# Will this change to a Trainium2 kernel pass its check?

The kernel runs 3 model parts in a row (commandr, nemotron, minicpmd) on the 8 cores of one Trainium2 chip. It is written with Tile and Bass and kept as a source tree under src/, which a build step joins into one file. The check builds it, runs it in the instruction-level simulator with the race detector on, and compares the outputs with a reference. The source before the change passes.

## The change

~~~diff
--- a/src/commandr/layer.py
+++ b/src/commandr/layer.py
@@ -65,7 +65,7 @@
         return exchange.fold_aside(k, y, k.arena.get("c.fold", [P, x.shape[1]], F32)[:], recv, x)
     ps = exchange.fold(k, bank, recv, [x])
     k.nc.scalar.copy(out=y, in_=ps[:])
-def hand_over(k, b, x_next, norm, filler):
+def hand_over(k, b, x_next, norm, filler, flip):
     pipe = gemm.Pipe(k, "c_out")
     pieces = [out.piece(k, b, pipe, j, (1, 2, 3)) for j in range(NEXT_OWN)]
     filler.add(out.piece(k, b, pipe, NEXT_OWN, (4, 5)))
@@ -107,6 +107,7 @@
         r.gather_rows(everyone, mine)
         add_up(k, b, 2, late)
         filler.fill(2)
+        flip()
     k.stream.release(everyone[0:1, 0:16])
 def last_buffers(b):
     i = NEXT_OWN % 2
--- a/src/commandr/plan.py
+++ b/src/commandr/plan.py
@@ -12,7 +12,7 @@
         ],
     ),
     **pack(LOW, [("c.hT", KT * TOKENS * 2, "start", "c.ffn")]),
-    **pack(LOW, [(f"c.{name}{i}", CORES * TOKENS * 2, "c.out0", "c.sum") for i in range(2) for name in ("part", "recv")]),
+    **pack(LOW, [(f"c.{name}{i}", CORES * TOKENS * 2, "c.out0", ("c.out0", "c.sum")[i]) for i in range(2) for name in ("part", "recv")]),
     **pack(
         LOW + 24,
         [
--- a/src/commandr/write.py
+++ b/src/commandr/write.py
@@ -1,20 +1,21 @@
 from src.commandr.config import D, OWN, TOKENS, TT
 from src.common import root, transpose
 from src.common.hw import BF, CORES, P
-def flips(k, b, banks):
-    b.ynat = k.arena.get("c.ynat", [P, TT, OWN, P], BF)
-    jobs = []
-    for tt in range(TT):
-        box = []
-        def start(tt=tt, box=box):
-            src = [b.yT[:, j, tt * P : (tt + 1) * P] for j in range(OWN)]
-            box.append(transpose.blocks(k, "yflip", banks[tt % len(banks)], src, P))
-        jobs.append((0.4, start, lambda tt=tt, box=box: k.nc.scalar.copy(out=b.ynat[:, tt, :, :], in_=box[0][:])))
-    return jobs
-def send(k, b):
-    b.full = k.nc.dram_tensor("c_full", [TOKENS, D], BF)
-    places = b.full[:, :].rearrange("(t p) (j r d) -> p t j r d", p=P, r=CORES, d=P)
-    root.send(k, b.full, lambda r: places[:, :, :, r, :], b.ynat[:])
-def save(k, b, out):
-    k.nc.sync.dma_start(out=out[:, :], in_=b.full[:, :], cond=k.root)
+class Part:
+    def __init__(self, k, b, first, end):
+        self.k, self.b, self.tiles = k, b, range(first, end)
+        self.cols = slice(first * D // OWN, end * D // OWN)
+        self.nat = k.arena.get("c.ynat", [P, TT, len(self.tiles), P], BF, part=TT * first * P * 2)
+    def flip(self, banks):
+        for tt in range(TT):
+            src = [self.b.yT[:, j, tt * P : (tt + 1) * P] for j in self.tiles]
+            ps = transpose.blocks(self.k, "yflip", banks[tt % len(banks)], src, P)
+            self.k.nc.scalar.copy(out=self.nat[:, tt, :, :], in_=ps[:])
+    def send(self):
+        n = (self.cols.stop - self.cols.start)
+        self.full = self.k.nc.dram_tensor(f"c_full{self.tiles[0]}", [TOKENS, n], BF)
+        places = self.full[:, :].rearrange("(t p) (j r d) -> p t j r d", p=P, r=CORES, d=P)
+        root.send(self.k, self.full, lambda r: places[:, :, :, r, :], self.nat[:])
+    def save(self, out):
+        self.k.nc.sync.dma_start(out=out[:, self.cols], in_=self.full[:, :], cond=self.k.root)
 
--- a/src/minicpmd/ffn.py
+++ b/src/minicpmd/ffn.py
@@ -1,23 +1,26 @@
 from src.common import gated, gemm
 from src.common.hw import BF, F32, P
 from src.minicpmd.config import B, FF, FT, KT, LAST
-from src.minicpmd.loads import BLOCKS
+from src.minicpmd.loads import FFN_STEP
 def prepare(k, b):
     b.hid = k.arena.get("m.hid", [P, FT, B], BF)
     k.nc.gpsimd.memset(b.hid[0:LAST, FT - 1, :], 0.0)
 def weight(k, part, t, m):
     at = min(m * P, FF - P)
-    c = next(c for c, cols in BLOCKS if c <= at < c + cols)
-    half = KT // 2
-    return k.stream[f"m.{part}.{c}.{t // half * half}"][:, t % half, at - c : at - c + P]
+    return k.stream[f"m.{part}.{t // FFN_STEP * FFN_STEP}"][:, t % FFN_STEP, at : at + P]
 def hidden(k, b, h, banks):
     nc = k.nc
     both = []
     for part, bank in zip(("gate", "up"), banks):
         ps = k.arena.bank("m" + part, [P, FT, B], F32, bank)
-        for m in range(FT):
-            gemm.accumulate(k, ps[:, m, :], [(weight(k, part, t, m), h[:, t, :]) for t in range(KT)])
-        k.stream.free(*(f"m.{part}.{c}.{i}" for c, _ in BLOCKS for i in (0, KT // 2)))
+        for t in range(KT):
+            for m in range(FT):
+                nc.tensor.matmul(
+                    ps[:, m, :], lhsT=weight(k, part, t, m), rhs=h[:, t, :],
+                    start=t + m == 0, stop=t == KT - 1 and m == FT - 1, skip_group_check=True,
+                )
+            if (t + 1) % FFN_STEP == 0:
+                k.stream.free(f"m.{part}.{t + 1 - FFN_STEP}")
         both.append(ps)
     gate, up = both
     t = k.arena.get("m.gate", [P, FT, B], F32)
--- a/src/minicpmd/loads.py
+++ b/src/minicpmd/loads.py
@@ -2,7 +2,7 @@
 from src.common.stream import Load, in_runs, rows_by_tile
 from src.minicpmd.config import D, FF, FT, HC, KT, LAT, LT, NOPE, OK, OT, QD, ROPE, ST
 STEP = KT // 10
-BLOCKS = [(0, 256), (256, 256), (512, 288)]
+FFN_STEP = 2
 Q_COLS, KV_COLS = HC * QD, LAT + ROPE
 def queries(k):
     w_q, w_kv = k.ins["minicpmd_w_q"], k.ins["minicpmd_w_kv"]
@@ -33,10 +33,9 @@
 def ffn(k):
     res = []
     for part in ("gate", "up"):
-        for c, cols in BLOCKS:
-            src = k.ins[f"minicpmd_w_{part}"][:, c : c + cols]
-            aside = part == "up" and c == BLOCKS[-1][0]
-            res += [Load(f"m.{part}.{c}.{i}", [P, KT // 2, cols], rows_by_tile(src, i, i + KT // 2), aside=aside) for i in (0, KT // 2)]
+        for i in range(0, KT, FFN_STEP):
+            src = rows_by_tile(k.ins[f"minicpmd_w_{part}"], i, i + FFN_STEP)
+            res.append(Load(f"m.{part}.{i}", [P, FFN_STEP, FF], src, aside=part == "up" and i >= KT // 2))
     w = k.ins["minicpmd_w_down"]
     for m in range(FT):
         first = min(m * P, FF - P)
--- a/src/nemotron/layer.py
+++ b/src/nemotron/layer.py
@@ -29,7 +29,7 @@
     b.own0 = k.arena.get("n.own0", [P, OWN * TOKENS], BF)
     mine = bass.ds(k.vector_pid * (OWN * TOKENS), OWN * TOKENS)
     k.nc.vector.tensor_copy(out=b.own0[:], in_=x.rearrange("p t n -> p (t n)")[:, mine])
-def attend(k, b, opened):
+def attend(k, b, half, opened):
     get = k.arena.get
     b.qraw = get("n.qraw", [P, HEADS, TOKENS], BF)
     b.kraw = get("n.kraw", [P, TOKENS], BF)
@@ -45,7 +45,7 @@
     soft = get("n.soft", [P, 2, 2, HEADS], F32)
     b.soft = soft[:].rearrange("p u a h -> p u a h")
     b.mixT = get("n.mixT", [P, HEADS, TOKENS], BF)
-    qkv.project(k, b, (0, 1, 2))
+    qkv.project(k, b, (0, 1, 2), half)
     r = opened()
     qkv.rotate(k, b, (3, 6, 7))
     qkv.turn_values(k, b, 2)
@@ -103,6 +103,6 @@
     k.nc.vector.tensor_tensor(out=b.next[:], in0=ps[:].rearrange("p (j t) -> p j t", t=NEXT), in1=b.own1[:, :, 0:NEXT], op=ALU.add)
     r.gather(x_next, b.next[:].rearrange("p j t -> p (j t)"))
     r.close()
-    fill(3)
+    fill(9)
     k.nc.gpsimd.tensor_copy(out=b.yT[:, :, 0:NEXT], in_=b.next[:])
 
--- a/src/nemotron/loads.py
+++ b/src/nemotron/loads.py
@@ -1,24 +1,21 @@
 from src.common.hw import P
 from src.common.stream import Load, rows_by_tile
 from src.nemotron.config import D, HEADS, KT, OWN, UP, UT
-UP_COLS = 3 * P
+UP_STEP = 2
 OUT_COLS = 384
 def qkv(k):
     res = []
     for part, cols in (("q", HEADS * P), ("k", P), ("v", P)):
         for i in range(0, KT, KT // 2):
-            res.append(Load(f"n.{part}.{i}", [P, KT // 2, cols], rows_by_tile(k.ins[f"nemotron_w_{part}"], i, i + KT // 2)))
+            src = rows_by_tile(k.ins[f"nemotron_w_{part}"], i, i + KT // 2)
+            res.append(Load(f"n.{part}.{i}", [P, KT // 2, cols], src, aside=part != "q"))
     return res
 def proj(k):
     w = k.ins["nemotron_w_o"]
     return [Load(f"n.o.{i}", [P, KT // 2, OWN * P], rows_by_tile(w, i, i + KT // 2)) for i in range(0, KT, KT // 2)]
 def up(k):
     w = k.ins["nemotron_w_up"]
-    res = []
-    for i in range(0, KT, KT // 2):
-        for c in range(0, UP, UP_COLS):
-            res.append(Load(f"n.up.{c}.{i}", [P, KT // 2, UP_COLS], rows_by_tile(w[:, c : c + UP_COLS], i, i + KT // 2)))
-    return res
+    return [Load(f"n.up.{i}", [P, UP_STEP, UP], rows_by_tile(w, i, i + UP_STEP)) for i in range(0, KT, UP_STEP)]
 def down(k):
     w = k.ins["nemotron_w_down"]
     return [Load(f"n.down.{c}", [P, UT, OUT_COLS], rows_by_tile(w[:, c : c + OUT_COLS], 0, UT)) for c in range(0, D, OUT_COLS)]
--- a/src/nemotron/mlp.py
+++ b/src/nemotron/mlp.py
@@ -1,10 +1,9 @@
 from src.common import gemm
 from src.common.hw import ACT, ALU, CORES, F32, P
-from src.nemotron.config import GROUPS, HEADS, KT, LATE, NEXT, OWN, TOKENS, UP, UT
-from src.nemotron.loads import OUT_COLS, UP_COLS
+from src.nemotron.config import GROUPS, HEADS, KT, LATE, NEXT, OWN, TOKENS, UT
+from src.nemotron.loads import OUT_COLS, UP_STEP
 def up(k, b, banks):
     nc = k.nc
-    half = KT // 2
     sums, early, late, hid, hid2 = (k.tc.alloc_semaphore(f"n_{s}") for s in ("sums", "early", "late", "hid", "hid2"))
     two = [slice(m, min(m + 2, UT)) for m in range(0, UT, 2)]
     tiles = [k.arena.bank("nup", [P, ms.stop - ms.start, TOKENS], F32, bank) for ms, bank in zip(two, banks)]
@@ -14,10 +13,9 @@
             h, place = b.h[kt]
             for ms, ps in zip(two, tiles):
                 for i, m in enumerate(range(ms.start, ms.stop)):
-                    c, o = m * P // UP_COLS, m * P % UP_COLS
                     last = kt == KT - 1 and m == ms.stop - 1
                     res = nc.tensor.matmul(
-                        ps[:, i, :], lhsT=w[c][:, kt % half, o : o + P], rhs=h[:, place, :],
+                        ps[:, i, :], lhsT=w[kt // UP_STEP][:, kt % UP_STEP, m * P : (m + 1) * P], rhs=h[:, place, :],
                         start=kt == 0 and i == 0, stop=last, skip_group_check=True,
                     )
         res.then_inc(sums, 1)
@@ -35,18 +33,16 @@
         square(b.hidB).then_inc(hid2, 1)
     for first, after in GROUPS:
         kts = range(first, after)
-        names = [f"n.up.{c}.{first // half * half}" for c in range(0, UP, UP_COLS)]
-        w = [k.stream[name] for name in names]
+        w = {step: k.stream[f"n.up.{step * UP_STEP}"] for step in {kt // UP_STEP: 0 for kt in kts}}
         end = kts[-1] == KT - 1
-        done = {(sums, 1): [b.h[first][0][:]] + [x[:] for x in w] + ([] if end else whole)}
+        done = {(sums, 1): [b.h[first][0][:]] + [x[:] for x in w.values()] + ([] if end else whole)}
         if end:
             done |= {(early, len(two)): [], (late, len(two)): whole, (hid, 1): [b.hidA[:]], (hid2, 1): [b.hidB[:]]}
         with k.tc.tile_critical(name="up", done=done):
             multiply(kts, w)
             if end:
                 activate()
-        if kts[-1] % half == half - 1:
-            k.stream.free(*names)
+        k.stream.free(*(f"n.up.{kt - UP_STEP + 1}" for kt in kts if (kt + 1) % UP_STEP == 0))
 def operands(k, name, tile, moving):
     c, o = tile * P // OUT_COLS * OUT_COLS, tile * P % OUT_COLS
     w = k.stream[f"n.{name}.{c}"]
--- a/src/nemotron/plan.py
+++ b/src/nemotron/plan.py
@@ -29,9 +29,10 @@
             ("n.rtmp", 2 * TOKENS * 4, "c.out1", "n.attn"),
         ],
     ),
-    **pack(LOW, [("n.x1", WIDE, "n.qkv", "n.norm2")]),
+    **pack(LOW, [("n.x1", WIDE, "n.attn", "n.norm2")]),
     **pack(LOW + 9, [("aside", 24 * KB, "n.norm2", "m.q")]),
-    **pack(LOW + 33, [("n.h", WIDE, "n.norm1", "n.qkv")]),
+    **pack(LOW, [("n.h", WIDE, "n.norm1", "n.qkv")]),
+    **pack(LOW + 33, [("aside0", 9 * KB, "c.out0", "n.qkv")]),
     **pack(LOW + 33, [("n.h2", WIDE, "n.norm2", "n.up")]),
     **pack(LOW + 33, [("n.partB", KT * LATE * 2, "n.down", "n.sum")]),
     **pack(LOW + 54, [("n.own0", ROWS * 2, "c.out0", "n.proj")]),
--- a/src/nemotron/qkv.py
+++ b/src/nemotron/qkv.py
@@ -4,7 +4,7 @@
 HALF = KT // 2
 def weight(k, part, kt, cols):
     return k.stream[f"n.{part}.{kt // HALF * HALF}"][:, kt % HALF, cols]
-def project(k, b, banks):
+def project(k, b, banks, middle):
     nc = k.nc
     low = k.arena.bank("nq", [P, 2, TOKENS], F32, banks[0])
     high = k.arena.bank("nqk", [P, 2, TOKENS], F32, banks[1])
@@ -19,6 +19,8 @@
         if kt % HALF == HALF - 1:
             k.stream.free(*(f"n.{part}.{kt // HALF * HALF}" for part in "qkv"))
             k.stream.hold()
+        if kt == HALF - 1:
+            middle()
     nc.vector.tensor_copy(out=b.kraw[:], in_=high[:, 0, :])
     nc.scalar.copy(out=b.vraw[:], in_=val[:])
     nc.vector.tensor_copy(out=b.qraw[:, 2, :], in_=high[:, 1, :])
--- a/src/schedule.py
+++ b/src/schedule.py
@@ -1,6 +1,8 @@
 from contextlib import ExitStack
 from src import setup
 from src.commandr import layer as commandr
+from src.commandr.config import NEXT_OWN
+from src.commandr.config import OWN as C_OWN
 from src.commandr import write as c_write
 from src.common import norms
 from src.common.hw import BF, CORES, P
@@ -22,12 +24,15 @@
         minicpmd.turn_constants(k, m, 7)
     commandr.project(k, c, constants)
     commandr.feed(k, c)
+    k.stream.open_aside("aside0")
     norms.tables(k)
     n.x0 = k.arena.get("n.x0", [P, OWN, CORES, TOKENS], BF)
     norm = nemotron.column_norm(k, 0)
-    commandr.hand_over(k, c, n.x0, norm, k.filler)
+    c.parts = [c_write.Part(k, c, first, end) for first, end in ((0, NEXT_OWN), (NEXT_OWN, C_OWN))]
+    commandr.hand_over(k, c, n.x0, norm, k.filler, lambda: c.parts[0].flip((3, 2, 1)))
     return norm
 def second_layer(k, c, n, m, norm):
+    c.parts[0].send()
     x = n.x0[:].rearrange("p j r t -> p (j r) t")
     nemotron.normalize(k, n, x, norm, "a", 1)
     nemotron.take_own(k, n, x)
@@ -37,9 +42,9 @@
         r.scatter(recv, part)
     def turn_first_output():
         commandr.add_up(k, c, 3, commandr.ALL, 6)
-        run_jobs(c_write.flips(k, c, (3, 4)))
+        c.parts[1].flip((3, 4, 7))
     norm = nemotron.column_norm(k, 5)
-    r = nemotron.attend(k, n, lambda: nemotron.open_middle(k, n, norm, recv))
+    r = nemotron.attend(k, n, lambda: c.parts[0].save(k.outs[0]), lambda: nemotron.open_middle(k, n, norm, recv))
     nemotron.middle(k, n, r, norm, last_tiles, turn_first_output)
     m.x = k.arena.get("m.x", [P, CORES, OWN * NEXT], BF)
     r = nemotron.open_hand_over(k, n, m.x[:])
@@ -55,11 +60,11 @@
         if s == 0:
             k.filler.drain()
             n_write.scatter(k, n)
-            c_write.send(k, c)
+            c.parts[1].send()
             k.stream.open_aside("aside2")
             k.stream.open_aside("aside3")
         if s == SEQ - 1:
-            c_write.save(k, c, k.outs[0])
+            c.parts[1].save(k.outs[0])
         if s < SEQ:
             run_jobs(cache.flips(k, m, s, (6, 7)))
     def turn_second_output():
~~~

## Review

The change moves n.h to LOW, starts the planned life of n.x1 there later, adds a plan entry called aside0, and splits the first output into two parts. Hazards so far: n.h and n.x1 now both at LOW, aside0 at LOW + 33. src/schedule.py opens aside0 in the change. How does src/common/stream.py size its ring, choose a load for an aside, open it and free it?

~~~text
$ cat -n src/common/stream.py | sed -n '1,80p'
1	from src.common.hw import BF, F32, P, width
2	class Load:
3	    def __init__(self, name, shape, source=None, parts=None, begin=None, aside=False):
4	        self.name, self.shape = name, shape
5	        self.aside = aside
6	        self.parts = parts or [(lambda tile: tile[:], source)]
7	        self.begin = begin
8	    @property
9	    def bytes(self):
10	        n = width(BF)
11	        for s in self.shape[1:]:
12	            n *= s
13	        return n
14	LANES = {"sync": 16, "scalar": 3, "gpsimd": 6}
15	class Stream:
16	    def __init__(self, k, base, size):
17	        self.k, self.base, self.size = k, base, size
18	        self.queue = []
19	        self.aside = []
20	        self.live = {}
21	        self.sems = {e: [k.tc.alloc_semaphore(f"load_{e}{i}") for i in range(n)] for e, n in LANES.items()}
22	        self.ration = None
23	        self.gates = {t: k.arena.get(f"k.gate{width(t)}", [1, 16], t) for t in (BF, F32)}
24	    def start(self, tile, parts, engine):
25	        sems = self.sems[engine]
26	        sem = sems.pop(0)
27	        sems.append(sem)
28	        with self.k.tc.tile_critical(name="load", done={(sem, 16 * len(parts)): [tile[:]]}):
29	            for out, source in parts:
30	                getattr(self.k.nc, engine).dma_start(out=out, in_=source).then_inc(sem, 16)
31	    def push(self, loads):
32	        self.queue += loads
33	        self.pump()
34	    def free(self, *names):
35	        for name in names:
36	            del self.live[name]
37	        self.pump()
38	    def hold(self):
39	        self.ration = 0
40	    def release(self, arrival, ration=None):
41	        self.ration = ration
42	        self.k.nc.sync.dma_start(out=self.gates[arrival.dtype][:], in_=arrival)
43	        self.pump()
44	    def open_aside(self, name):
45	        at, size, _, _ = self.k.arena.plan[name]
46	        self.aside.append((at - self.base, at - self.base + size))
47	    def room(self, load, nbytes):
48	        for i, (at, end) in enumerate(self.aside if load.aside else ()):
49	            if at + nbytes <= end:
50	                self.aside[i] = (at + nbytes, end)
51	                return at
52	        gaps, at = [], 0
53	        for first, end in sorted((first, end) for first, end, _ in self.live.values() if first >= 0) + [(self.size, 0)]:
54	            gaps.append((first - at, at))
55	            at = end
56	        return min((gap for gap in gaps if gap[0] >= nbytes), default=(0, None))[1]
57	    def pump(self):
58	        while self.queue and self.ration != 0:
59	            load = self.queue[0]
60	            nbytes = -(-load.bytes // 32) * 32
61	            at = self.room(load, nbytes)
62	            if at is None:
63	                return
64	            self.queue.pop(0)
65	            if self.ration:
66	                self.ration -= 1
67	            tile = self.k.arena.at(load.name, load.shape, BF, self.base + at)
68	            self.live[load.name] = (at, at + nbytes, tile)
69	            if load.begin:
70	                load.begin(tile)
71	                continue
72	            self.start(tile, [(store(tile), source) for store, source in load.parts], "sync")
73	    def __getitem__(self, name):
74	        assert name in self.live, f"{name} is not loaded; the ring holds {sorted(self.live)}"
75	        return self.live[name][2]
76	RUN = 512
77	def in_runs(source):
78	    n = source.shape[1]
79	    cut = lambda x, i: x[:, i : min(n, i + RUN)]
80	    return [(lambda tile, i=i: cut(tile, i), cut(source, i)) for i in range(0, n, RUN)]
~~~

stream.py lines 44 to 51 keep an aside as a shrinking range used only by loads marked aside; LANES gives sync 16 semaphores (line 14). Open hazards: remote writes into n.x1 over n.h, lane reuse with more loads. Where do n.h, n.x1 and the Round for n.x1 come into being in src/nemotron/layer.py, relative to the projection?

~~~text
$ cat -n src/nemotron/layer.py | sed -n '1,80p'
1	from types import SimpleNamespace
2	from concourse import bass
3	from src.common import exchange, norms, rope
4	from src.common.exchange import Round
5	from src.common.hw import ALU, BF, CORES, F32, P
6	from src.common.vectors import Vectors
7	from src.nemotron import attention, mlp, qkv
8	from src.nemotron.config import D, EPS, GROUPS, HEADS, LATE, NEXT, OWN, TOKENS, TT, UT
9	def spread(tile):
10	    return [tile[:, 0:32], tile[:, 32:64]]
11	def constants(k):
12	    b = SimpleNamespace()
13	    b.vectors = Vectors(k, "n", {v: k.ins[f"nemotron_{v}"] for v in ("g_a", "b_a", "g_m", "b_m")})
14	    b.angles = rope.Angles(k, "n", {n: k.ins[f"nemotron_{n}"] for n in ("cos", "sin")}, TOKENS, spread, "gpsimd", (1.0, 0.0))
15	    return b
16	def turn_constants(k, b, banks):
17	    b.columns = b.vectors.turn(banks[0])
18	    b.cos, b.sin = b.angles.turn(banks[1:])
19	def column_norm(k, bank):
20	    return norms.ColumnNorm(k, "n", OWN, TOKENS, bank)
21	def normalize(k, b, x, norm, which, bank):
22	    name, size = {"a": "n.h", "m": "n.h2"}[which], TOKENS * 2
23	    groups = [k.arena.get(name, [P, end - first, TOKENS], BF, part=first * size) for first, end in GROUPS]
24	    b.h = [(g, t - first) for g, (first, end) in zip(groups, GROUPS) for t in range(first, end)]
25	    mean, rstd = (k.arena.get(f"n.{v}", [P, TOKENS], F32)[:] for v in ("mean", "rstd"))
26	    norm.finish(bank, mean, rstd, D, EPS)
27	    norms.column_scale(k, x, groups, mean, rstd, b.columns[f"g_{which}"], b.columns[f"b_{which}"])
28	def take_own(k, b, x):
29	    b.own0 = k.arena.get("n.own0", [P, OWN * TOKENS], BF)
30	    mine = bass.ds(k.vector_pid * (OWN * TOKENS), OWN * TOKENS)
31	    k.nc.vector.tensor_copy(out=b.own0[:], in_=x.rearrange("p t n -> p (t n)")[:, mine])
32	def attend(k, b, opened):
33	    get = k.arena.get
34	    b.qraw = get("n.qraw", [P, HEADS, TOKENS], BF)
35	    b.kraw = get("n.kraw", [P, TOKENS], BF)
36	    b.qT = get("n.qT", [P, HEADS, TOKENS], BF)
37	    b.kT = get("n.kT", [P, TOKENS], BF)
38	    b.v = get("n.v", [P, TT, P], BF)
39	    b.vraw = get("n.vraw", [P, TOKENS], BF)
40	    b.pA = get("n.pA", [P, HEADS, P], BF)
41	    b.pB = get("n.pB", [P, HEADS, TOKENS], BF)
42	    b.pTA = get("n.pTA", [P, HEADS, TOKENS], BF)
43	    b.pTB = get("n.pTB", [P, HEADS, TOKENS - P], BF)
44	    b.rtmp = get("n.rtmp", [P, 2, TOKENS], F32)
45	    soft = get("n.soft", [P, 2, 2, HEADS], F32)
46	    b.soft = soft[:].rearrange("p u a h -> p u a h")
47	    b.mixT = get("n.mixT", [P, HEADS, TOKENS], BF)
48	    qkv.project(k, b, (0, 1, 2))
49	    r = opened()
50	    qkv.rotate(k, b, (3, 6, 7))
51	    qkv.turn_values(k, b, 2)
52	    attention.run(k, b, ((0, 2), (6, 7), 0))
53	    return r
54	def open_middle(k, b, norm, more):
55	    get = k.arena.get
56	    b.mixed = get("n.mixed", [P, CORES, HEADS, TOKENS], BF)
57	    b.x1 = get("n.x1", [P, CORES, OWN, TOKENS], BF)
58	    b.rows = norm.rows_buffers()
59	    return Round(k, [b.mixed[:], b.x1[:], b.rows[1], more], 5).open()
60	def middle(k, b, r, norm, first, last):
61	    get = k.arena.get
62	    b.own1 = get("n.own1", [P, OWN, TOKENS], F32)
63	    send = get("n.send", [P, OWN, TOKENS], BF)
64	    mine, everyone = b.rows
65	    r.gather(b.mixed[:].rearrange("p r g t -> p r (g t)"), b.mixT[:].rearrange("p g t -> p (g t)"))
66	    first(r)
67	    k.stream.release(b.mixed[0:1, CORES - 1, 0, 0:16], 2)
68	    for j in range(OWN):
69	        ps = mlp.project(k, b, j, j % 2)
70	        k.nc.vector.tensor_tensor(out=b.own1[:, j, :], in0=ps[:], in1=b.own0[:, j * TOKENS : (j + 1) * TOKENS], op=ALU.add)
71	        k.nc.scalar.copy(out=send[:, j, :], in_=b.own1[:, j, :])
72	        if j:
73	            norm.sum()
74	        norm.square(send[:, j, :])
75	        if j:
76	            part = slice(0, 2) if j == 1 else slice(2, 3)
77	            r.gather(b.x1[:, :, part, :], send[:, part, :])
78	    norm.sum()
79	    norm.rows()
80	    r.gather_rows(everyone, mine)
~~~

In src/nemotron/layer.py open_middle (lines 54 to 59) declares n.x1 for its Round after the projection is issued. In which order does src/schedule.py run the rounds, the asides, the flips, the send and the save before the change?

~~~text
$ cat -n src/schedule.py | sed -n '1,76p'
1	from contextlib import ExitStack
2	from src import setup
3	from src.commandr import layer as commandr
4	from src.commandr import write as c_write
5	from src.common import norms
6	from src.common.hw import BF, CORES, P
7	from src.minicpmd import cache
8	from src.minicpmd import layer as minicpmd
9	from src.minicpmd import queries
10	from src.minicpmd.config import SEQ
11	from src.nemotron import layer as nemotron
12	from src.nemotron import mlp as n_mlp
13	from src.nemotron import write as n_write
14	from src.nemotron.config import NEXT, OWN, TOKENS
15	def run_jobs(jobs):
16	    for _, start, finish in jobs:
17	        start()
18	        finish()
19	def first_layer(k, c, n, m):
20	    def constants():
21	        nemotron.turn_constants(k, n, (7, 5, 6))
22	        minicpmd.turn_constants(k, m, 7)
23	    commandr.project(k, c, constants)
24	    commandr.feed(k, c)
25	    norms.tables(k)
26	    n.x0 = k.arena.get("n.x0", [P, OWN, CORES, TOKENS], BF)
27	    norm = nemotron.column_norm(k, 0)
28	    commandr.hand_over(k, c, n.x0, norm, k.filler)
29	    return norm
30	def second_layer(k, c, n, m, norm):
31	    x = n.x0[:].rearrange("p j r t -> p (j r) t")
32	    nemotron.normalize(k, n, x, norm, "a", 1)
33	    nemotron.take_own(k, n, x)
34	    recv, part = commandr.last_buffers(c)
35	    def last_tiles(r):
36	        k.filler.drain()
37	        r.scatter(recv, part)
38	    def turn_first_output():
39	        commandr.add_up(k, c, 3, commandr.ALL, 6)
40	        run_jobs(c_write.flips(k, c, (3, 4)))
41	    norm = nemotron.column_norm(k, 5)
42	    r = nemotron.attend(k, n, lambda: nemotron.open_middle(k, n, norm, recv))
43	    nemotron.middle(k, n, r, norm, last_tiles, turn_first_output)
44	    m.x = k.arena.get("m.x", [P, CORES, OWN * NEXT], BF)
45	    r = nemotron.open_hand_over(k, n, m.x[:])
46	    nemotron.normalize(k, n, n.x1[:].rearrange("p r j t -> p (r j) t"), norm, "m", 2)
47	    nemotron.feed(k, n)
48	    def add_fillers():
49	        minicpmd.prepare(k, m)
50	        k.filler.add(queries.absorb_weights(k, m, 3) + n_mlp.down_rest(k, n, (7, 6)))
51	    nemotron.hand_over(k, n, r, m.x[:], add_fillers, k.filler.fill)
52	    k.filler.fill(1)
53	def third_layer(k, c, n, m):
54	    def turn_cache(s):
55	        if s == 0:
56	            k.filler.drain()
57	            n_write.scatter(k, n)
58	            c_write.send(k, c)
59	            k.stream.open_aside("aside2")
60	            k.stream.open_aside("aside3")
61	        if s == SEQ - 1:
62	            c_write.save(k, c, k.outs[0])
63	        if s < SEQ:
64	            run_jobs(cache.flips(k, m, s, (6, 7)))
65	    def turn_second_output():
66	        n_write.add(k, n, (6, 7))
67	        n_write.flip(k, n, 6)
68	    minicpmd.attend(k, m, turn_cache)
69	    minicpmd.finish(k, m, (turn_second_output, lambda: n_write.send(k, n), lambda: n_write.save(k, n, k.outs[1])))
70	def run(tc, ins, outs):
71	    with ExitStack() as stack:
72	        k = setup.context(tc, ins, outs, stack)
73	        c, n, m = setup.start(k)
74	        norm = first_layer(k, c, n, m)
75	        second_layer(k, c, n, m, norm)
76	        third_layer(k, c, n, m)
~~~

src/schedule.py puts the new send before normalize and the save inside project. How does src/common/root.py guard a send and its arrival?

~~~text
$ cat -n src/common/root.py | sed -n '1,29p'
1	from concourse import mybir
2	from concourse.libnrt import (
3	    TRN2_NUM_CORES_PER_NODE,
4	    PhysicalAddress,
5	    get_dma_mask_from_physical,
6	    logical_to_physical_core_id,
7	)
8	from src.common.hw import CORES, GROUP
9	SLOTS = 4
10	def physical(logical, slot):
11	    return logical_to_physical_core_id(logical, slot, trn_type="TRN2")
12	def engines(arm, sender):
13	    first = arm.logical - arm.logical % CORES
14	    return get_dma_mask_from_physical(physical(first + sender, arm.node_id_4), physical(first, arm.node_id_4))
15	def send(k, full, part, src):
16	    tc = k.tc
17	    dst = full[:, :]
18	    with tc.collective(replica_groups=GROUP, shared_outs=[dst], sems=1, stream="root", alternate_barrier_sems=True) as cc:
19	        (recv,) = cc.sems
20	        for arm in tc.SwitchCoreId([mybir.EngineType.Pool], n=SLOTS * TRN2_NUM_CORES_PER_NODE):
21	            rank = arm.logical % CORES
22	            target = PhysicalAddress.from_phys(physical(arm.logical - rank, arm.node_id_4))
23	            cc.remote_dma(
24	                part(rank), src, remote_sem=recv, pid=target.pnc, routing_id=target.rid,
25	                dma_engine_mask=engines(arm, rank),
26	            )
27	            if rank == 0:
28	                total = sum(bin(engines(arm, r)).count("1") for r in range(CORES))
29	                cc.wait_inc(recv, total, acquire=[dst])
~~~

src/common/root.py line 18 opens its collective in the stream named root with alternating barrier semaphores. The change makes a further send. Hazard: a third send taking the first set of barrier semaphores again. Which code in lib/ allots the sets and orders their reuse?

~~~text
$ grep -rnE alternate_barrier_sems lib/concourse
(library or docs, not printed)
~~~

The docstring in lib/concourse/tile.py speaks of the two barrier sets at lines 2363 to 2369. What must the kernel guarantee for the third collective of a stream with alternating sets, and is the entry of a collective a barrier that waits for released tiles?

~~~text
$ cat -n lib/concourse/tile.py | sed -n '2324,2403p'
(library or docs, not printed)
~~~

n.x1 over n.h and the third root send are taken as closed from here on. In which order does src/minicpmd/loads.py, before the change, list the loads that follow, which of them go aside, and how large are they?

~~~text
$ cat -n src/minicpmd/loads.py | sed -n '1,44p'
1	from src.common.hw import P
2	from src.common.stream import Load, in_runs, rows_by_tile
3	from src.minicpmd.config import D, FF, FT, HC, KT, LAT, LT, NOPE, OK, OT, QD, ROPE, ST
4	STEP = KT // 10
5	BLOCKS = [(0, 256), (256, 256), (512, 288)]
6	Q_COLS, KV_COLS = HC * QD, LAT + ROPE
7	def queries(k):
8	    w_q, w_kv = k.ins["minicpmd_w_q"], k.ins["minicpmd_w_kv"]
9	    res = [Load("m.uk", [P, LT, HC * NOPE], k.ins["minicpmd_w_uk"].rearrange("(c p) h e -> p c (h e)", p=P), aside=True)]
10	    split = STEP * Q_COLS
11	    wide = lambda ap: ap.rearrange("p (k m) -> p k m", k=STEP)
12	    for i in range(0, KT, STEP):
13	        q, kv = (rows_by_tile(w, i, i + STEP) for w in (w_q, w_kv))
14	        parts = [(lambda t: wide(t[:, 0:split]), q), (lambda t: wide(t[:, split:]), kv)]
15	        res.append(Load(f"m.qkv.{i}", [P, STEP * (Q_COLS + KV_COLS)], parts=parts, aside=True))
16	    return res
17	def q_weights(k, t, head):
18	    at = t % STEP * Q_COLS + head * QD
19	    return k.stream[f"m.qkv.{t // STEP * STEP}"][:, at : at + P]
20	def kv_weights(k, t, first, last):
21	    at = STEP * Q_COLS + t % STEP * KV_COLS
22	    return k.stream[f"m.qkv.{t // STEP * STEP}"][:, at + first : at + last]
23	def cache(k, s):
24	    res = []
25	    for part, width in (("lat", LAT), ("rot", ROPE)):
26	        src = k.ins[f"minicpmd_{part}_past"][s].rearrange("(p t) c -> p (t c)", p=P)
27	        res.append(Load(f"m.{part}.{s}", [P, ST * width], parts=in_runs(src)))
28	    return res
29	def mix(k):
30	    w_uv = k.ins["minicpmd_w_uv"].rearrange("(c p) h e -> p c h e", p=P)
31	    uv = [w_uv[:, c].rearrange("p h e -> p (h e)") for c in range(LT)]
32	    return [Load(f"m.uv.{c}", [P, D], parts=in_runs(w)) for c, w in enumerate(uv)] + [Load("m.o", [P, OK, OT * P], rows_by_tile(k.ins["minicpmd_w_o"], 0, OK))]
33	def ffn(k):
34	    res = []
35	    for part in ("gate", "up"):
36	        for c, cols in BLOCKS:
37	            src = k.ins[f"minicpmd_w_{part}"][:, c : c + cols]
38	            aside = part == "up" and c == BLOCKS[-1][0]
39	            res += [Load(f"m.{part}.{c}.{i}", [P, KT // 2, cols], rows_by_tile(src, i, i + KT // 2), aside=aside) for i in (0, KT // 2)]
40	    w = k.ins["minicpmd_w_down"]
41	    for m in range(FT):
42	        first = min(m * P, FF - P)
43	        res.append(Load(f"m.down.{m}", [P, D], parts=in_runs(w[first : first + P, :])))
44	    return res
~~~

m.uk and m.qkv are aside loads. In which order does src/setup.py push the loads of the three layers into the stream, and how is the ring sized?

~~~text
$ cat -n src/setup.py | sed -n '1,54p'
1	from types import SimpleNamespace
2	from src.commandr import layer as commandr
3	from src.commandr import loads as c_loads
4	from src.commandr.config import OWN as C_OWN
5	from src.commandr.plan import BUFFERS as COMMANDR
6	from src.common import norms, rope
7	from src.common.arena import Arena
8	from src.common.consts import Consts
9	from src.common.filler import Filler
10	from src.common.hw import P
11	from src.common.plan import SHARED
12	from src.common.stream import Stream
13	from src.minicpmd import layer as minicpmd
14	from src.minicpmd import loads as m_loads
15	from src.minicpmd import turn
16	from src.minicpmd.config import EPS as M_EPS
17	from src.minicpmd.config import SEQ
18	from src.minicpmd.plan import BUFFERS as MINICPMD
19	from src.nemotron import layer as nemotron
20	from src.nemotron import loads as n_loads
21	from src.nemotron.config import EPS as N_EPS
22	from src.nemotron.plan import BUFFERS as NEMOTRON
23	def context(tc, ins, outs, stack):
24	    k = SimpleNamespace(tc=tc, nc=tc.nc, ins=ins, outs=outs)
25	    k.arena = Arena(tc, stack, {**SHARED, **COMMANDR, **NEMOTRON, **MINICPMD})
26	    at, size, _, _ = k.arena.plan["ring"]
27	    k.stream = Stream(k, at, size)
28	    k.filler = Filler()
29	    stack.enter_context(tc.manual_schedule())
30	    k.consts = Consts(k, (N_EPS, M_EPS))
31	    return k
32	def queue_loads(k):
33	    k.stream.push(c_loads.ffn(k) + sum((c_loads.out(k, j) for j in range(C_OWN)), []))
34	    k.stream.push(n_loads.qkv(k) + n_loads.proj(k) + n_loads.up(k) + n_loads.down(k))
35	    caches = [m_loads.cache(k, s) for s in range(SEQ)]
36	    k.stream.push(m_loads.queries(k) + caches[0] + caches[1] + m_loads.mix(k) + caches[2] + caches[3] + m_loads.ffn(k))
37	def core_index(k):
38	    k.sync_pid, k.pid = (e.partition_id() for e in (k.nc.sync, k.nc.gpsimd))
39	    k.root = k.sync_pid < 1
40	def start(k):
41	    norms.tables(k)
42	    k.vector_pid = k.nc.vector.partition_id()
43	    head = c_loads.start(k)
44	    c = commandr.start(k, head)
45	    c.angles.widen()
46	    k.consts.more()
47	    k.consts.crot = k.consts.selection("crot", P, rope.interleaved)
48	    n, m = nemotron.constants(k), minicpmd.constants(k)
49	    queue_loads(k)
50	    core_index(k)
51	    n.angles.widen()
52	    k.consts.nrot = k.consts.selection("nrot", P, rope.halves(32))
53	    m.turn = turn.make(k, m.tables)
54	    return c, n, m
~~~

src/setup.py line 29 enters manual_schedule without engines=, so inside that region each engine issues in program order, and src/common/stream.py lines 47 to 51 let a later aside load take the remainder of any opened aside. Hazard now: leftover aside room in minicpmd. Which widths does src/minicpmd/config.py give, so that m.uk and m.qkv can be summed?

~~~text
$ cat -n src/minicpmd/config.py | sed -n '1,22p'
1	from src.common.hw import CORES, P
2	B = 32
3	SEQ = B // CORES
4	D = 2560
5	KT = D // P
6	HEADS = 40
7	HC = HEADS // CORES
8	NOPE, ROPE = 64, 32
9	QD = NOPE + ROPE
10	LAT = 256
11	LT = LAT // P
12	PAST = 2048
13	ST = PAST // P
14	FF = 6400 // CORES
15	FT = 7
16	LAST = 96
17	OT = 5
18	OK = 10
19	EPS = 1e-6
20	SCALE = 0.102062073
21	Q_AT, R_AT, L_AT, K_AT = 0, LT * HC * SEQ, LT * HC * SEQ + HC * SEQ, LT * HC * SEQ + HC * SEQ + LT * SEQ
22	SLOT = K_AT + SEQ
~~~

Config gives m.uk 2*5*64*2 = 1280 bytes and m.qkv 2*(480+288)*2 = 3072. src/common/stream.py lines 57 to 72 pump loads in queue order, so an n.k load that is placed before aside0 opens would leave room in aside0 for later loads. Which sizes do the commandr loads ahead of the n.q loads have?

~~~text
$ cat -n src/commandr/loads.py | sed -n '1,35p'
1	from src.commandr import norm
2	from src.commandr.config import COLS, D, FF, HEADS, KT, OWN, TT
3	from src.common.hw import P
4	from src.common.stream import Load, rows_by_partition, rows_by_tile
5	QKV_STEP = 8
6	def prompt(k, tt):
7	    x = k.ins["commandr_x"][tt * P : (tt + 1) * P, :]
8	    return [Load(f"c.x{tt}", [P, D], x, begin=None if tt else norm.measured_load(k, x))]
9	def qkv(k, i):
10	    out = []
11	    for part, cols in (("q", HEADS * P), ("k", P), ("v", P)):
12	        src = rows_by_partition(k.ins[f"commandr_w_{part}"], i, i + QKV_STEP)
13	        out.append(Load(f"c.{part}.{i}", [P, QKV_STEP, cols], src))
14	    return out
15	def start(k):
16	    groups = [qkv(k, i) for i in range(0, KT, QKV_STEP)]
17	    x = [prompt(k, tt) for tt in range(TT)]
18	    return x[0] + groups[0] + x[1] + groups[1] + x[2] + groups[2] + groups[3]
19	def ffn(k):
20	    out = []
21	    for c in range(0, FF, 2 * P):
22	        cols = min(2 * P, FF - c)
23	        for part in ("gate", "up"):
24	            src = k.ins[f"commandr_w_{part}"][:, c : c + cols]
25	            for i in (0, KT // 2):
26	                out.append(Load(f"c.{part}.{c // P}.{i}", [P, KT // 2, cols], rows_by_partition(src, i, i + KT // 2)))
27	    return out
28	def out(k, j):
29	    res = []
30	    for c in range(j * D // OWN, (j + 1) * D // OWN, COLS):
31	        for part in ("o", "down"):
32	            w = k.ins[f"commandr_w_{part}"]
33	            tiles = w.shape[0] // P
34	            res.append(Load(f"c.{part}.{c}", [P, tiles, COLS], rows_by_tile(w[:, c : c + COLS], 0, tiles)))
35	    return res
~~~

The commandr out loads sum to 8*(4096+7168) = 90112, n.q to 2*9216 and n.k, n.v to 4*3072. Packing the listed sizes by stream.py line 56, assuming each commandr group is freed whole, puts n.k.0, n.k.12 and n.v.0 in the ring and leaves n.v.12, so aside0 keeps 9216-3072 = 6144 bytes. Nothing closes the new hazard yet: this remainder would later be taken first by m.uk (1280) and m.qkv.0 (3072) under stream.py lines 48 to 51, over n.h2 at LOW + 33 and over n.partB at the same address. Which lines of src/ take n.partB, free m.uk or m.qkv, hold or release the stream, or open an aside?

~~~text
$ grep -rnE 'n\.part|open_aside|stream\.(hold|release|free)|m\.uk|root\.send' src
src/nemotron/layer.py:67:    k.stream.release(b.mixed[0:1, CORES - 1, 0, 0:16], 2)
src/nemotron/layer.py:83:    k.stream.open_aside("aside")
src/nemotron/layer.py:84:    k.stream.release(everyone[0:1, 0:16])
src/nemotron/layer.py:89:    b.partA = get("n.partA", [P, CORES, OWN, NEXT], BF)
src/nemotron/layer.py:90:    b.partB = get("n.partB", [P, CORES, OWN, LATE], BF)
src/nemotron/mlp.py:49:            k.stream.free(*names)
src/nemotron/mlp.py:60:        k.stream.free("n.o.0", f"n.o.{half}")
src/nemotron/mlp.py:81:                k.stream.free(f"n.down.{core * OUT_COLS}")
src/nemotron/plan.py:36:    **pack(LOW + 33, [("n.partB", KT * LATE * 2, "n.down", "n.sum")]),
src/nemotron/plan.py:55:            ("n.partA", KT * NEXT * 2, "n.up", "n.hand"),
src/nemotron/qkv.py:20:            k.stream.free(*(f"n.{part}.{kt // HALF * HALF}" for part in "qkv"))
src/nemotron/qkv.py:21:            k.stream.hold()
src/nemotron/write.py:24:    root.send(k, b.full, lambda r: places[:, :, r, :], b.ynat[:].rearrange("p t j d -> p t (j d)"))
src/schedule.py:59:            k.stream.open_aside("aside2")
src/schedule.py:60:            k.stream.open_aside("aside3")
src/commandr/layer.py:28:        k.stream.free(f"c.x{tt}")
src/commandr/layer.py:94:        k.stream.hold()
src/commandr/layer.py:110:    k.stream.release(everyone[0:1, 0:16])
src/commandr/ffn.py:33:            k.stream.free(*(f"c.{part}.{c}.{i}" for part in ("gate", "up") for i in (0, KT // 2)))
src/commandr/qkv.py:25:            k.stream.free(*(f"c.{part}.{i}" for part in "qkv"))
src/commandr/out.py:14:            k.stream.free(f"c.o.{c}", f"c.down.{c}")
src/commandr/write.py:17:    root.send(k, b.full, lambda r: places[:, :, :, r, :], b.ynat[:])
src/common/stream.py:44:    def open_aside(self, name):
src/minicpmd/mix.py:14:    k.stream.free(*(f"m.uv.{c}" for c in range(LT)))
src/minicpmd/mix.py:25:    k.stream.free("m.o")
src/minicpmd/queries.py:6:    b.ukT = k.arena.get("m.ukT", [NOPE, HC, LT, P], BF)
src/minicpmd/queries.py:12:            uk = k.stream["m.uk"]
src/minicpmd/queries.py:19:                k.stream.free("m.uk")
src/minicpmd/queries.py:31:    k.stream.free(*(f"m.qkv.{i}" for i in range(0, KT, STEP)))
src/minicpmd/plan.py:25:            ("m.ukT", LT * HC * P * 2, "n.down", "m.q"),
src/minicpmd/attention.py:72:    k.stream.free(f"m.lat.{s}")
src/minicpmd/ffn.py:20:        k.stream.free(*(f"m.{part}.{c}.{i}" for c, _ in BLOCKS for i in (0, KT // 2)))
src/minicpmd/ffn.py:34:    k.stream.free(*(f"m.down.{m}" for m in range(FT)))
src/minicpmd/cache.py:26:        k.stream.free(f"m.rot.{s}")
src/minicpmd/loads.py:9:    res = [Load("m.uk", [P, LT, HC * NOPE], k.ins["minicpmd_w_uk"].rearrange("(c p) h e -> p c (h e)", p=P), aside=True)]
~~~

Of the n.k and n.v loads, n.v.12 alone takes aside0. Lines 83 to 84 of nemotron/layer.py open aside and release the stream before n.h2 is taken (schedule.py line 46), and m.uk would take aside0 at LOW + 36, under n.h2. What does Tile do when a new tile covers one that is still read later?

~~~text
$ grep -rnE 'offset=|overlap|deadlock|same bytes|still live|after (it|its).*releas' docs
(library or docs, not printed)
~~~

The Tile page docs/trainium-docs/programming-models/02-tile.md answered at line 48, for tiles placed with offset=: Tile holds back a tile's first write until whatever tiles were written there before, on any of the same bytes, are past their last use. The wait for m.uk's last reader is thus likely a cycle. The lane reuse stays open. Does the check report a deadlock?

## Verdict

1. The change opens aside0 (9216 bytes at LOW + 33, planned until n.qkv) after feed and marks n.k and n.v aside.
2. The commandr ffn loads are freed by whole chunks (commandr/ffn.py 33). Best-fit packing (stream.py 52-56) of the commandr, n.q, n.k and n.v loads then already puts n.k.0, n.k.12 and n.v.0 into the ring. Left over are gaps of 2048, 2048 and 1024 bytes, so only n.v.12 (3072) takes aside0; 9216-3072 = 6144 bytes remain.
3. stream.py 48-51 never closes an aside and tries aside0 first. m.uk (1280) and m.qkv.0 (3072) are aside loads, so they take LOW + 36 onward instead of aside at LOW + 9.
4. nemotron/layer.py 84 releases the stream; m.uk is likely loaded there, before n.h2 (LOW + 33, 9216 bytes) is taken at schedule.py 46. n.h2 then waits for m.uk, whose readers (fillers added at schedule.py 50) follow the matmuls on n.h2. That is a cycle; this risk weighs most.
5. n.x1 over n.h and the alternating root sets: taken as closed.
6. Open: sync lane reuse with more loads; it weighs less.

Forecast: deadlock.

## The check

~~~text
tile_stack_commandr_nemotron_minicpmd.py: 50 modules, 2107 lines
E   concourse.bass_interp.DeadlockException: Deadlock detected!
E   Tile n_h2_337_4010 (needed by I-4034, InstTensorTensor from src/common/norms.py:65) is waiting for a slot of tag 'n_h2_337' (without tag= or offset=, a tile's tag is its name) of pool 'arena' (bufs=1); live tiles on the bytes of that tag's free slots: m_uk_321_3938.
E   Tile m_lat_1_358_4158 (needed by I-8905, InstRemoteWaitInc from src/common/stream.py:28) is waiting for a slot of tag 'm_lat_1_358' (without tag= or offset=, a tile's tag is its name) of pool 'arena' (bufs=1); live tiles on the bytes of that tag's free slots: n_up_2_213_2418, n_up_4_214_2423.
E   If tiles on the same bytes must be live at the same time, give one of them other bytes, for example with offset= or a larger ring window.
Core 0 deadlocked waiting for tile slot n_h2_337_4010 (space=SB, bytes=147456, tag=Some("n_h2_337_arena_95")) in I-4034
Core 0 deadlocked waiting for tile slot m_lat_1_358_4158 (space=SB, bytes=1048576, tag=Some("m_lat_1_358_arena_95")) in I-8905
(cores stuck: [0]; every core's waits and its program are in check.log)
1 failed
~~~

## Finding the cause

The check reported a build deadlock: n_h2_337 waits for a slot under the live m_uk_321, and m_lat_1_358 waits behind live n_up tiles. Whether n.v.12 also lies in aside0 was not shown. Does check.log name the places or owners of m_uk, n_v_12 and n_k tiles?

~~~text
$ grep -rnE 'm_uk|n_v_|n_k_|m_qkv_0' check.log
26946:I-2153:  SP DMACopy out=[sym_ap(n_k_0_183_2150)] in=[sym_ap(nemotron_w_k)] queue=qSPDynamicHW mode=Copy oob_is_err=True cce_op=AluOpType.bypass single_packet=False ant_dge_precooked=True  update:S[load_sync0]+=16 layer=timed_kernel
26949:I-2158:  SP DMACopy out=[sym_ap(n_k_12_184_2155)] in=[sym_ap(nemotron_w_k)] queue=qSPDynamicHW mode=Copy oob_is_err=True cce_op=AluOpType.bypass single_packet=False ant_dge_precooked=True  update:S[load_sync1]+=16 layer=timed_kernel
26952:I-2163:  SP DMACopy out=[sym_ap(n_v_0_185_2160)] in=[sym_ap(nemotron_w_v)] queue=qSPDynamicHW mode=Copy oob_is_err=True cce_op=AluOpType.bypass single_packet=False ant_dge_precooked=True  update:S[load_sync2]+=16 layer=timed_kernel
27019:I-2255:  SP DMACopy out=[sym_ap(n_v_12_201_2252)] in=[sym_ap(nemotron_w_v)] queue=qSPDynamicHW mode=Copy oob_is_err=True cce_op=AluOpType.bypass single_packet=False ant_dge_precooked=True  update:S[load_sync3]+=16 layer=timed_kernel
28048:I-3941:  SP DMACopy out=[sym_ap(m_uk_321_3938)] in=[sym_ap(minicpmd_w_uk)] queue=qSPDynamicHW mode=Copy oob_is_err=True cce_op=AluOpType.bypass single_packet=False ant_dge_precooked=True  update:S[load_sync10]+=16 layer=timed_kernel
28051:I-3946:  SP DMACopy out=[sym_ap(m_qkv_0_322_3943)] in=[sym_ap(minicpmd_w_q)] queue=qSPDynamicHW mode=Copy oob_is_err=True cce_op=AluOpType.bypass single_packet=False ant_dge_precooked=True  update:S[load_sync11]+=16 layer=timed_kernel
28052:I-3947:  SP DMACopy no_sync_deps=[I-3946] out=[sym_ap(m_qkv_0_322_3943)] in=[sym_ap(minicpmd_w_kv)] queue=qSPDynamicHW mode=Copy oob_is_err=True cce_op=AluOpType.bypass single_packet=False ant_dge_precooked=True  update:S[load_sync11]+=16 layer=timed_kernel
30714:E   Tile n_h2_337_4010 (needed by I-4034, InstTensorTensor from src/common/norms.py:65) is waiting for a slot of tag 'n_h2_337' (without tag= or offset=, a tile's tag is its name) of pool 'arena' (bufs=1); live tiles on the bytes of that tag's free slots: m_uk_321_3938.
~~~

The check reported a build deadlock with n_h2_337 under the live m_uk_321. The change also raises the argument of a fill from 3 to 9 in src/nemotron/layer.py. Does fill in src/common/filler.py stop quietly when the jobs run out?

~~~text
$ cat -n src/common/filler.py | sed -n '1,23p'
1	class Filler:
2	    def __init__(self):
3	        self.jobs, self.open = [], []
4	    def add(self, jobs):
5	        self.jobs += jobs
6	    def settle(self):
7	        for finish in self.open:
8	            finish()
9	        self.open = []
10	    def step(self):
11	        self.settle()
12	        us, start, finish = self.jobs.pop(0)
13	        start()
14	        if finish:
15	            self.open.append(finish)
16	        return us
17	    def fill(self, us):
18	        while us > 0 and self.jobs:
19	            us -= self.step()
20	    def drain(self, keep=0):
21	        while len(self.jobs) > keep:
22	            self.step()
23	        self.settle()
~~~

The check reported a build deadlock with n_h2_337 under the live m_uk_321. The packing count rests on the commandr out loads being freed only after aside0 opens. When does src/commandr/out.py free each pair of loads?

~~~text
$ cat -n src/commandr/out.py | sed -n '1,18p'
1	from src.commandr.config import COLS, FT, HEADS, TOKENS
2	from src.common.hw import CORES, F32, P
3	TILE_US = 2.2
4	def tile_job(k, b, pipe, tile, bank, part):
5	    c = tile * P // COLS * COLS
6	    o = tile * P - c
7	    def start():
8	        w_o, w_down = k.stream[f"c.o.{c}"], k.stream[f"c.down.{c}"]
9	        pairs = [(w_o[:, g, o : o + P], b.mixT[:, g, :]) for g in range(HEADS)]
10	        pairs += [(w_down[:, f, o : o + P], b.hidT[:, f, :]) for f in range(FT)]
11	        ps = k.arena.bank("out", [P, TOKENS], F32, bank)
12	        pipe.run(ps, pairs, [w_o, w_down, b.mixT, b.hidT], part[:, tile % CORES, :], part)
13	        if (tile + 1) * P % COLS == 0:
14	            k.stream.free(f"c.o.{c}", f"c.down.{c}")
15	    return TILE_US, start, None
16	def piece(k, b, pipe, j, banks):
17	    part = b.part[j % 2]
18	    return [tile_job(k, b, pipe, j * CORES + core, banks[core % len(banks)], part) for core in range(CORES)]
~~~

The check reported a build deadlock with n_h2_337 under the live m_uk_321. src/minicpmd/queries.py frees m.uk at line 19 and m.qkv at line 31 by the earlier grep. Does its code keep m.uk live until the fillers run?

~~~text
$ cat -n src/minicpmd/queries.py | sed -n '1,34p'
1	from src.common import gemm, norms
2	from src.common.hw import ACT, ALU, BF, F32, P
3	from src.minicpmd.config import B, EPS, HC, K_AT, KT, L_AT, LAT, LT, NOPE, Q_AT, QD, R_AT, ROPE, SEQ
4	from src.minicpmd.loads import STEP, kv_weights, q_weights
5	def absorb_weights(k, b, bank):
6	    b.ukT = k.arena.get("m.ukT", [NOPE, HC, LT, P], BF)
7	    jobs = []
8	    for h0 in range(0, HC, 4):
9	        heads = range(h0, min(HC, h0 + 4))
10	        box = []
11	        def start(heads=heads, box=box):
12	            uk = k.stream["m.uk"]
13	            ps = k.arena.bank("ukflip", [NOPE, len(heads), LT, P], BF, bank)
14	            for i, h in enumerate(heads):
15	                for c in range(LT):
16	                    k.nc.tensor.transpose(out=ps[:, i, c, :], in_=uk[:, c, h * NOPE : (h + 1) * NOPE], identity=k.consts.ident[:])
17	            box.append(ps)
18	            if heads[-1] == HC - 1:
19	                k.stream.free("m.uk")
20	        jobs.append((0.6, start, lambda h=heads, box=box: k.nc.vector.tensor_copy(out=b.ukT[:, h[0] : h[-1] + 1, :, :], in_=box[0][:])))
21	    return jobs
22	def project(k, b, h, banks):
23	    nc = k.nc
24	    q = k.arena.bank("mq", [P, HC, B], F32, banks[0])
25	    for head in range(HC):
26	        gemm.accumulate(k, q[:, head, :], [(q_weights(k, t, head), h[:, t, :]) for t in range(KT)])
27	    kv = k.arena.bank("mkv", [P, LT + 1, B], F32, banks[1])
28	    for c in range(LT):
29	        gemm.accumulate(k, kv[:, c, :], [(kv_weights(k, t, c * P, (c + 1) * P), h[:, t, :]) for t in range(KT)])
30	    gemm.accumulate(k, kv[0:QD, LT, :], [(kv_weights(k, t, LAT + ROPE - QD, LAT + ROPE), h[:, t, :]) for t in range(KT)])
31	    k.stream.free(*(f"m.qkv.{i}" for i in range(0, KT, STEP)))
32	    b.qsb = k.arena.get("m.qsb", [P, HC, B], BF)
33	    nc.vector.tensor_copy(out=b.qsb[0:QD, :, :], in_=q[0:QD, :, :])
34	    b.kraw = k.arena.get("m.kraw", [P, B], BF)
~~~

check.log lines 26946 to 27019 show n_k_0, n_k_12 and n_v_0 loaded in sequence, and n_v_12 later, as the packing count gave; filler.py stops quietly, out.py frees pairs later, and queries.py looks m.uk up at line 12, reads it at 16 and frees it at 19. Does an aside0 of exactly one n.v.12 load remove the deadlock?

The message names n_h2_337, which needs bytes under the live m_uk_321. The changed src/nemotron/plan.py gives aside0 9 KB at LOW + 33. The aside opens after feed, when n.k.0, n.k.12 and n.v.0 already fit in the ring, so n.v.12 (12*128*2 = 3072 bytes) takes 3072 of 9216 and 6144 remain. Stream.room never closes an aside and tries aside0 first. At the release in src/nemotron/layer.py (line 84 before the change), m.uk (1280) and m.qkv.0 (3072) go there. Then n.h2 is taken on LOW + 33 to LOW + 42 and waits for m.uk, which absorb_weights reads and frees only after the feed that needs n.h2 (src/schedule.py lines 47 to 51). The oversized aside0 line set it off.

~~~diff
--- a/src/nemotron/plan.py
+++ b/src/nemotron/plan.py
@@ -32,7 +32,7 @@
     **pack(LOW, [("n.x1", WIDE, "n.attn", "n.norm2")]),
     **pack(LOW + 9, [("aside", 24 * KB, "n.norm2", "m.q")]),
     **pack(LOW, [("n.h", WIDE, "n.norm1", "n.qkv")]),
-    **pack(LOW + 33, [("aside0", 9 * KB, "c.out0", "n.qkv")]),
+    **pack(LOW + 33, [("aside0", 3 * KB, "c.out0", "n.qkv")]),
     **pack(LOW + 33, [("n.h2", WIDE, "n.norm2", "n.up")]),
     **pack(LOW + 33, [("n.partB", KT * LATE * 2, "n.down", "n.sum")]),
     **pack(LOW + 54, [("n.own0", ROWS * 2, "c.out0", "n.proj")]),
~~~

The build likely completes: n.v.12 fills aside0 exactly, no room is left for m.uk, and m.uk and m.qkv.0 go to aside at LOW + 9. The run then likely passes; the least certain points are the sync lane reuse and the send from part0.

~~~text
tile_stack_commandr_nemotron_minicpmd.py: 50 modules, 2107 lines
Relative error of output 0 in the simulator: 4.578e-03
Relative error of output 1 in the simulator: 8.293e-03
Relative error of output 2 in the simulator: 8.812e-03
1 passed
~~~

## Why

In src/nemotron/plan.py the change gave aside0 9 KB at LOW + 33. By the packing count n.k.0, n.k.12 and n.v.0 were already in the ring, so only n.v.12 (3072 bytes) took aside0 and 6144 bytes stayed free. Stream.room in src/common/stream.py keeps that remainder and tries aside0 first, so m.uk (1280 bytes) went there, under n.h2. The build stopped with n_h2_337 waiting on bytes of the live m_uk_321, while the jobs of absorb_weights, which read and free m.uk, are queued after the feed that uses n.h2. Shrinking aside0 to 3 KB was the sole edit, and the check passed. The runs do not isolate the m_lat_1 wait. In these runs, m.uk placed under n.h2 ahead of that feed failed; m.uk kept off those bytes held.

Read before the verdict: src/common/stream.py:1-80, src/nemotron/layer.py:1-80, src/schedule.py:1-76, src/common/root.py:1-29, lib/concourse/tile.py:2324-2403, src/minicpmd/loads.py:1-44, src/setup.py:1-54, src/minicpmd/config.py:1-22, src/commandr/loads.py:1-35.
